# Will this change to a Trainium2 kernel pass its check?

The kernel runs 3 model parts in a row (pe, gru, lumina) on the 8 cores of one Trainium2 chip. It is written with Tile and Bass and kept as a source tree under src/, which a build step joins into one file. The check builds it, runs it in the instruction-level simulator with the race detector on, and compares the outputs with a reference. The source before the change passes.

## The change

~~~diff
--- a/src/lumina/layer.py
+++ b/src/lumina/layer.py
@@ -11,7 +11,7 @@
     def behind(self):
         self.k.x.off(self.k.sp, "nall")
         for key, pieces in self.loads[2:]:
-            self.k.stream.pieces(key, pieces, self.free, 4)
+            self.k.stream.pieces(key, pieces, self.free)
 class Angles:
     def __init__(self, k):
         self.batch, self.mark = enter.load_angles(k), None
--- a/src/lumina/mlp.py
+++ b/src/lumina/mlp.py
@@ -1,7 +1,8 @@
 from src.common import banks
 from src.common.names import ACT, ALU, P
 from src.lumina import mod, reduce
-from src.lumina.config import GATE_M, HC, INPUT_PARTS, KC, PARTS, TOKENS
+from src.common.warm import warm
+from src.lumina.config import GATE_M, HC, INPUT_PARTS, KC, OWN, PARTS, TOKENS
 BANKS_GATE, BANKS_UP, BANKS_DOWN, BANKS_SUM, BANKS_ROWS, BANK_SHIFT = (banks.of(n) for n in ("gate", "gated", "part2", "sum2", "rows2", "shift2"))
 AHEAD = 3
 def shift_columns(k, free):
@@ -72,6 +73,7 @@
     k.dve.after(k.dve, x2_mark)
     for spread in spreads[8:]:
         k.pe.after(*spread)
+    warm(k, BANKS_ROWS[0], 6)
     sums = [part_sums(k, half, chunks) for half, chunks in enumerate(PARTS)]
     for half, chunks in enumerate(PARTS):
         follow(half, sb.l_yn[:, P * chunks.start : P * chunks.stop], *output(k, half, sums[half]))
@@ -81,16 +83,25 @@
     groups = [slice(chunks.start + each * side, chunks.start + each * (side + 1)) for side in range(2)]
     return [(group, *reduce.sums(k, group, BANKS_SUM[2 * half + side])) for side, group in enumerate(groups)]
 def output(k, half, groups):
-    nc, sb, marks = k.nc, k.sb, []
+    nc, sb, marks, gated = k.nc, k.sb, [], []
+    for side, (group, total, mark) in enumerate(groups):
+        n, t = group.stop - group.start, sb.l_yt[:, group]
+        if side == 0:
+            k.dve.after(k.pe, mark)
+            gate = mod.vector(k, GATE_M, group.start, n).unsqueeze(2).broadcast_to([P, n, OWN])
+            gated.append((k.dve, k.dve.mark(nc.vector.tensor_mul(t, total, gate))))
+        else:
+            k.act.after(k.pe, mark)
+            for i in range(n):
+                inst = nc.scalar.activation(out=t[:, i], in_=total[:, i], func=ACT.Copy, scale=mod.vector(k, GATE_M, group.start + i))
+            gated.append((k.act, k.act.mark(inst)))
     for side, (line, copy) in enumerate(((k.act, nc.scalar.copy), (k.dve, nc.vector.tensor_copy))):
-        group, total, mark = groups[side]
-        n = group.stop - group.start
-        k.dve.after(k.pe, mark)
+        group, n = groups[side][0], groups[side][0].stop - groups[side][0].start
+        k.dve.after(*gated[side])
+        k.pe.after(k.dve, k.dve.mark(nc.vector.tensor_add(sb.l_y[:, group], sb.l_yt[:, group], sb.l_x2[:, group])))
         ps = sb.bank_bf(BANKS_ROWS[2 * half + side])[0:32, 0 : n * P]
         for i, m in enumerate(range(group.start, group.stop)):
-            gate, y = mod.vector(k, GATE_M, m), sb.l_y[:, m]
-            k.pe.after(k.dve, k.dve.mark(nc.vector.scalar_tensor_tensor(out=y, in0=total[:, i], scalar=gate, in1=sb.l_x2[:, m], op0=ALU.mult, op1=ALU.add)))
-            inst = nc.tensor.transpose(ps[:, i * P : (i + 1) * P], y, sb.k_ident[:, :])
+            inst = nc.tensor.transpose(ps[:, i * P : (i + 1) * P], sb.l_y[:, m], sb.k_ident[:, :])
         line.after(k.pe, k.pe.mark(inst))
         marks.append((line, line.mark(copy(sb.l_yn[:, P * group.start : P * group.stop], ps))))
     return marks
--- a/src/lumina/plan.py
+++ b/src/lumina/plan.py
@@ -64,6 +64,7 @@
     ("l_h2", V0 + 23296, (P, 12, 32), BF, "l_wo", "l_wo"),
     ("l_hid", V0 + 24064, (P, 4, 256), BF, "l_ff", "l_down"),
     ("l_sg", V0 + 26112, (P, 2, 256), F32, "l_ff", "l_ff"),
+    ("l_yt", V0 + 26112, (P, 12, 32), F32, "l_down", "end"),
     ("l_y", V0 + 29696, (P, 12, 32), BF, "l_down", "end"),
     ("l_yn", V0 + 30464, (32, 1536), BF, "l_down", "end"),
 )
~~~

## Review

The change touches layer.py, mlp.py and plan.py. What do the waits in src/lumina/mlp.py look like before the change, and which engines write the tiles of hidden?

~~~text
$ cat -n src/lumina/mlp.py | sed -n '1,80p'
1	from src.common import banks
2	from src.common.names import ACT, ALU, P
3	from src.lumina import mod, reduce
4	from src.lumina.config import GATE_M, HC, INPUT_PARTS, KC, PARTS, TOKENS
5	BANKS_GATE, BANKS_UP, BANKS_DOWN, BANKS_SUM, BANKS_ROWS, BANK_SHIFT = (banks.of(n) for n in ("gate", "gated", "part2", "sum2", "rows2", "shift2"))
6	AHEAD = 3
7	def shift_columns(k, free):
8	    nc, sb, ps = k.nc, k.sb, k.sb.bank(BANK_SHIFT)[:, 0 : 2 * HC]
9	    for pair in (*free, (k.dve, k.gains)):
10	        k.pe.after(*pair)
11	    for i, (key, w) in enumerate((("l_gate", sb.l_w_gate), ("l_up", sb.l_w_up))):
12	        for i_half in range(2):
13	            k.stream.wait(k.pe, f"{key}{i_half}")
14	        for j in range(HC):
15	            for c in range(KC):
16	                out = ps[:, HC * i + j : HC * i + j + 1]
17	                inst = nc.tensor.matmul(out, lhsT=w[:, c, j * P : (j + 1) * P], rhs=sb.l_sh2[:, c : c + 1], start=(c == 0), stop=(c == KC - 1))
18	    k.dve.after(k.pe, k.pe.mark(inst))
19	    return k.dve.mark(nc.vector.tensor_copy(sb.l_bgu[:, :], ps))
20	def hidden(k, shifted, past):
21	    nc, sb = k.nc, k.sb
22	    hid, half = {}, INPUT_PARTS[0].stop
23	    root = sb.l_rsall[:, :, :].rearrange("p r t -> p (r t)")
24	    k.act.after(k.dve, shifted)
25	    k.dve.after(k.dve, shifted)
26	    def products(w, ps, j, chunks):
27	        for c in chunks:
28	            inst = nc.tensor.matmul(ps, lhsT=w[:, c, j * P : (j + 1) * P], rhs=sb.l_h2all[:, :, c], start=(c == 0), stop=(c == KC - 1), skip_group_check=True)
29	        return inst
30	    pairs = [(j, *(sb.bank(banks_of[j])[:, 0:TOKENS] for banks_of in (BANKS_GATE, BANKS_UP))) for j in range(HC)]
31	    k.x.arrived(k.pe, "h2a")
32	    for j, gate, up in pairs:
33	        products(sb.l_w_gate, gate, j, range(half))
34	        if j == HC // 2:
35	            k.pe.after(*past)
36	        products(sb.l_w_up, up, j, range(half))
37	    k.x.arrived(k.pe, "h2b")
38	    k.x.arrived(k.dve, "root")
39	    for j, gate, up in pairs:
40	        sg, u = sb.l_sg[:, j % 2], sb.l_u[:, j % 2]
41	        k.dve.after(k.pe, k.pe.mark(products(sb.l_w_gate, gate, j, range(half, KC))))
42	        k.dve.after(k.dve, hid.get(j - 2))
43	        k.act.after(k.dve, k.dve.mark(nc.vector.tensor_mul(sg, gate, root)))
44	        silu = k.act.mark(nc.scalar.activation(out=sg, in_=sg, func=ACT.Silu, bias=sb.l_bgu[:, j : j + 1], scale=1.0))
45	        k.dve.after(k.pe, k.pe.mark(products(sb.l_w_up, up, j, range(half, KC))))
46	        k.dve.chain(nc.vector.tensor_mul(u, up, root))
47	        k.dve.after(k.act, silu)
48	        bias = sb.l_bgu[:, HC + j : HC + j + 1]
49	        hid[j] = k.dve.mark(nc.vector.scalar_tensor_tensor(out=sb.l_hid[:, j], in0=u, scalar=bias, in1=sg, op0=ALU.add, op1=ALU.mult))
50	    return hid
51	def run(k, x2_mark, shifted, past, follow):
52	    nc, sb = k.nc, k.sb
53	    hid = hidden(k, shifted, past)
54	    k.send_free = k.x.so_far()
55	    k.stream.wait(k.pe, "l_down")
56	    spreads = []
57	    def product(m, j):
58	        k.pe.after(k.dve, hid[j])
59	        w, out = sb.l_w_down[:, j, m * P : (m + 1) * P], sb.bank(BANKS_DOWN[m % 4])[:, 0:TOKENS]
60	        return nc.tensor.matmul(out, lhsT=w, rhs=sb.l_hid[:, j], start=(j == 0), stop=(j == HC - 1))
61	    for m in range(AHEAD):
62	        for j in range(HC - 1):
63	            product(m, j)
64	    for m in range(KC):
65	        ps = sb.bank(BANKS_DOWN[m % 4])[:, 0:TOKENS]
66	        if m >= 4:
67	            k.pe.after(*spreads[m - 4])
68	        for j in range(HC - 1 if m < AHEAD else 0, HC):
69	            inst = product(m, j)
70	        spreads.append(reduce.spread(k, m, ps, k.pe.mark(inst)))
71	        reduce.send(k, "ff", spreads, "h2b")
72	    k.dve.after(k.dve, x2_mark)
73	    for spread in spreads[8:]:
74	        k.pe.after(*spread)
75	    sums = [part_sums(k, half, chunks) for half, chunks in enumerate(PARTS)]
76	    for half, chunks in enumerate(PARTS):
77	        follow(half, sb.l_yn[:, P * chunks.start : P * chunks.stop], *output(k, half, sums[half]))
78	def part_sums(k, half, chunks):
79	    k.x.arrived(k.pe, f"ff{half}")
80	    each = reduce.count(half) // 2
~~~

The lines showed l_sg written by DVE and ACT and l_u written by DVE in hidden, and four l_down product banks. What does plan.py place at V0 + 26112 to V0 + 30464 and which lifetimes do the tiles have there?

~~~text
$ cat -n src/lumina/plan.py | sed -n '1,80p'
1	from src.common.names import BF, F32, P
2	from src.pe.plan import A0, W_DN
3	W0 = 68608
4	V0 = 4096
5	L0, L1 = A0, A0 + 29184 + 18048
6	ROWS = (
7	    ("l_w_qkv", W0, (P, 12, 576), BF, "down", "l_qkv"),
8	    ("l_w_o", W0 + 13824, (P, 2, 1536), BF, "down", "l_wo"),
9	    ("l_w_mod", W_DN, (P, 12, 1152), BF, "start", "qkv"),
10	    ("l_w_gate", W0 + 47616, (P, 12, 512), BF, "gru", "l_ff"),
11	    ("l_w_up", W0 + 59904, (P, 12, 512), BF, "gru", "l_ff"),
12	    ("l_w_down", W0 + 72192, (P, 4, 1536), BF, "gru", "l_down"),
13	    ("l_silu", 3264, (P, 12), BF, "start", "wo"),
14	    ("l_modown", 3296, (P, 9), F32, "start", "gru"),
15	    ("l_mod", 3360, (P, 8, 9), F32, "start", "end"),
16	    ("l_g1", 3648, (P, 12), F32, "start", "end"),
17	    ("l_g2", 3712, (P, 12), F32, "start", "end"),
18	    ("l_th", 3776, (P, 12), F32, "start", "gru"),
19	    ("l_c0", 3872, (P, 12), F32, "start", "gru"),
20	    ("l_nT", L0 + 25856, (P, 6, 32), BF, "l_in", "l_in"),
21	    ("l_cx", L0 + 26240, (P, 6, 32), F32, "l_in", "l_in"),
22	    ("l_sqx", L0 + 27008, (P, 6, 32), BF, "l_in", "l_in"),
23	    ("l_rx", L0 + 27392, (P, 2, 32), F32, "l_in", "l_in"),
24	    ("l_nall", L0 + 7680, (P, 8, 6, 32), BF, "up", "l_qkv"),
25	    ("l_sh", 3936, (P, 12), BF, "start", "end"),
26	    ("l_brow", W0 + 22272, (P, 576), BF, "gru", "l_qkv"),
27	    ("l_f0", L0 + 5120, (P, 576), F32, "gru", "l_in"),
28	    ("l_f1", L0 + 10752, (P, 576), F32, "gru", "l_in"),
29	    ("l_f2", L0 + 13056, (P, 576), F32, "gru", "l_in"),
30	    ("l_f3", L0 + 15360, (P, 576), F32, "gru", "l_in"),
31	    ("l_f4", L0 + 52480, (P, 576), F32, "gru", "l_in"),
32	    ("l_f5", W0 + 19968, (P, 576), F32, "gru", "l_in"),
33	    ("l_xT", L1, (P, 12, 32), BF, "l_in", "l_wo"),
34	    ("l_angx", W0 + 84480, (P, 8, 2, 32, 2), BF, "gru", "l_in"),
35	    ("l_angn", L0 + 7424, (P, 2, 2, 32), BF, "up", "l_in"),
36	    ("l_cosT", W0 + 86784, (P, 256), BF, "gru", "l_qkv"),
37	    ("l_sinT", W0 + 87296, (P, 256), BF, "gru", "l_qkv"),
38	    ("l_recv", V0, (P, 8, 384), BF, "l_in", "l_down"),
39	    ("l_h2all", V0 + 6144, (P, 8, 12, 32), BF, "l_in", "l_ff"),
40	    ("l_sq", V0 + 18432, (P, 3, 256), BF, "l_qkv", "l_qkv"),
41	    ("l_rs", V0 + 19968, (P, 3, 256), F32, "l_qkv", "l_qkv"),
42	    ("l_ln", V0 + 23040, (P, 3, 256), F32, "l_qkv", "l_qkv"),
43	    ("l_qg", V0 + 26112, (P, 3, 256), BF, "l_qkv", "l_qkv"),
44	    ("l_t1", V0 + 27648, (P, 3, 256), BF, "l_qkv", "l_qkv"),
45	    ("l_t2", V0 + 29184, (P, 3, 256), BF, "l_qkv", "l_qkv"),
46	    ("l_qa", W_DN + 19456, (P, 3, 256), BF, "gru", "l_att"),
47	    ("l_ka", W_DN + 20992, (P, 3, 256), BF, "gru", "l_att"),
48	    ("l_va", W_DN + 22528, (P, 2, 3, 66), BF, "gru", "l_att"),
49	    ("l_PT", V0 + 35328, (P, 3, 2, 256), BF, "l_att", "l_att"),
50	    ("l_mixt", V0 + 38400, (P, 2, 192), BF, "l_att", "l_att"),
51	    ("l_rec", V0 + 40448, (P, 3, 2), F32, "l_att", "l_att"),
52	    ("l_m2", V0 + 42496, (P, 6), BF, "l_att", "l_att"),
53	    ("l_mix", V0 + 42528, (P, 2, 256), BF, "l_in", "l_wo"),
54	    ("l_send", V0 + 43552, (P, 8, 12, 32), BF, "l_wo", "l_down"),
55	    ("l_x2", V0 + 18432, (P, 12, 32), F32, "l_wo", "l_down"),
56	    ("l_x2b", V0 + 19968, (P, 12, 32), BF, "l_wo", "l_wo"),
57	    ("l_c", V0 + 20736, (P, 12, 32), F32, "l_wo", "l_wo"),
58	    ("l_sq2", V0 + 22272, (P, 12, 32), BF, "l_wo", "l_wo"),
59	    ("l_rstd", V0 + 23040, (P, 2, 32), F32, "l_wo", "l_wo"),
60	    ("l_rsall", V0 + 33536, (P, 8, 32), F32, "l_in", "l_ff"),
61	    ("l_u", V0 + 19968, (P, 2, 256), F32, "l_ff", "l_ff"),
62	    ("l_sh2", 1312, (P, 12), BF, "start", "end"),
63	    ("l_bgu", 1280, (P, 8), F32, "start", "end"),
64	    ("l_h2", V0 + 23296, (P, 12, 32), BF, "l_wo", "l_wo"),
65	    ("l_hid", V0 + 24064, (P, 4, 256), BF, "l_ff", "l_down"),
66	    ("l_sg", V0 + 26112, (P, 2, 256), F32, "l_ff", "l_ff"),
67	    ("l_y", V0 + 29696, (P, 12, 32), BF, "l_down", "end"),
68	    ("l_yn", V0 + 30464, (32, 1536), BF, "l_down", "end"),
69	)
~~~

The change places l_yt at V0 + 26112 with 1536 bytes per partition, ending at V0 + 27648, over the l_ff tile l_sg and below l_y at V0 + 29696. Where in src/ are pieces, the stream waits and the module warm defined and used?

~~~text
$ grep -rnE 'def pieces|\.pieces\(|warm|def wait|stream\.wait' src
src/pe/first.py:2:from src.common.warm import warm
src/pe/first.py:85:    warm(k, project.BANK_SPARE, 3)
src/pe/norm.py:2:from src.common.warm import warm
src/pe/norm.py:33:    warm(k, spare, idle)
src/pe/output.py:41:            k.stream.wait(k.pe, f"w_o{i}")
src/pe/mlp.py:12:        k.stream.wait(k.pe, f"w_up{j // 4}")
src/pe/mlp.py:70:                    k.stream.wait(k.pe, f"w_dn{j // 4}")
src/pe/mlp.py:83:            k.stream.wait(k.pe, "w_dn_last")
src/gru/output.py:18:            k.stream.wait(k.pe, f"g_w_o{i}")
src/gru/layer.py:3:from src.common.warm import warm
src/gru/layer.py:10:            k.stream.pieces(key, parts, [(k.pe, mark), (k.pool, k.x2_moved), (k.dve, k.x2_read)])
src/gru/layer.py:28:        warm(k, banks.of("warm_gru"), 2)
src/gru/steps.py:38:        k.stream.wait(k.pe, f"g_w_back{i}")
src/gru/steps.py:68:        k.stream.wait(k.pe, f"g_w_in{i}")
src/schedule.py:6:from src.common.warm import warm
src/schedule.py:45:        k.x.to_first([y0.pieces(k, wide_rows, narrow_rows), y1.pieces(k, (4, sb.g_y1[0:32, 1], (k.act, last)))])
src/schedule.py:61:            k.x.to_first([y2[part].pieces(k, (0, rows, *ready))])
src/schedule.py:67:        k.x.to_first([y0_last.pieces(k, *last_rows), y1.pieces(k, (0, sb.g_y1[0:64, 0], *early_rows))])
src/schedule.py:70:        warm(k, banks.of("warm_wo2"), 10)
src/common/warm.py:1:def warm(k, bank, count):
src/common/banks.py:28:    ("warm_gru", (7,), "gru", "gru", ()),
src/common/banks.py:29:    ("shift", (7, 3), "gru", "gru", ("gate_z", "warm_gru")),
src/common/banks.py:35:    ("warm_in", (3,), "l_in", "l_in", ()),
src/common/banks.py:44:    ("warm_att", (7,), "l_att", "l_att", ("l_row",)),
src/common/banks.py:45:    ("early", (7,), "l_att", "l_att", ("l_row", "warm_att")),
src/common/banks.py:52:    ("warm_wo2", (6,), "l_wo", "l_wo", ("part", "shift2")),
src/common/stream.py:17:    def pieces(self, key, parts, free=(), most=LANES):
src/common/stream.py:24:            self.pieces(key, parts, free, most)
src/common/stream.py:25:    def wait(self, line, key):
src/common/results.py:8:    def pieces(self, k, *pieces):
src/lumina/output.py:3:from src.common.warm import warm
src/lumina/output.py:6:BANKS, BANKS_SUM, BANKS_NORM, BANK_SPARE = (banks.of(n) for n in ("part", "sum", "l_norm", "warm_wo2"))
src/lumina/output.py:11:        k.stream.wait(k.pe, f"l_w_o{i}")
src/lumina/output.py:48:    warm(k, BANK_SPARE, 3)
src/lumina/layer.py:10:            self.k.stream.pieces(key, pieces, self.free, 4)
src/lumina/layer.py:14:            self.k.stream.pieces(key, pieces, self.free, 4)
src/lumina/mlp.py:13:            k.stream.wait(k.pe, f"{key}{i_half}")
src/lumina/mlp.py:55:    k.stream.wait(k.pe, "l_down")
src/lumina/mod.py:21:        k.stream.wait(k.pe, f"l_mod{i}")
src/lumina/fold.py:13:            self.k.stream.wait(line, f"l_qkv{i}")
~~~

The change warms BANKS_ROWS[0] and leaves all bank tables as they were. Which physical banks do rows2, sum2, part2 and gate share, and what ranges do the rows declare?

~~~text
$ cat -n src/common/banks.py | sed -n '40,71p'
40	    ("l_max", (3, 4, 6), "l_att", "l_att", ()),
41	    ("l_out", (3, 4, 5), "l_att", "l_att", ("l_max",)),
42	    ("l_turn", (3, 4), "l_att", "l_att", ("l_max", "l_out")),
43	    ("l_row", (7, 2), "l_att", "l_att", ("l_score",)),
44	    ("warm_att", (7,), "l_att", "l_att", ("l_row",)),
45	    ("early", (7,), "l_att", "l_att", ("l_row", "warm_att")),
46	    ("part", (0, 1, 2, 6), "l_wo", "l_wo", ()),
47	    ("sum", (7, 0), "l_wo", "l_wo", ("part",)),
48	    ("rows1_early", (3,), "l_wo", "l_wo", ()),
49	    ("l_norm", (3, 4), "l_wo", "l_wo", ("rows1_early",)),
50	    ("down_late", (5,), "l_wo", "l_wo", ()),
51	    ("shift2", (6,), "l_wo", "l_wo", ("part",)),
52	    ("warm_wo2", (6,), "l_wo", "l_wo", ("part", "shift2")),
53	    ("rows0_late", (7,), "l_wo", "l_wo", ("sum",)),
54	    ("gate", (0, 2, 3, 5), "l_ff", "l_ff", ()),
55	    ("gated", (1, 6, 4, 7), "l_ff", "l_ff", ()),
56	    ("part2", (0, 1, 2, 6), "l_down", "l_down", ()),
57	    ("sum2", (3, 4, 2, 6), "l_down", "l_down", ("part2",)),
58	    ("rows2", (5, 7, 0, 1), "l_down", "l_down", ("part2",)),
59	)
60	def checked(rows):
61	    stage, table = STAGES.index, {}
62	    for i, (name, banks, first, last, _) in enumerate(rows):
63	        for other, others, a, b, _ in rows[:i]:
64	            meet = stage(first) <= stage(b) and stage(a) <= stage(last) and set(banks) & set(others)
65	            assert not meet or other in rows[i][4], (other, name)
66	        table[name] = banks
67	    return table
68	TABLE = checked(ROWS)
69	def of(name):
70	    banks = TABLE[name]
71	    return banks[0] if len(banks) == 1 else banks
~~~

The grep pointed to src/common/warm.py line 1 for warm. What does warm read and write, and does it wait on anything?

~~~text
$ cat -n src/common/warm.py | sed -n '1,30p'
1	def warm(k, bank, count):
2	    rhs = k.sb.k_mats[:, :, :].rearrange("p a b -> p (a b)")
3	    for _ in range(count):
4	        k.nc.tensor.matmul(k.sb.bank(bank), lhsT=k.sb.k_ident[:, :], rhs=rhs, start=True, stop=True)
~~~

The grep pointed to src/common/stream.py lines 17 to 25 for pieces with a default most=LANES. How are the lanes and semaphores chosen, and how are their counts waited on?

~~~text
$ cat -n src/common/stream.py | sed -n '1,60p'
1	LANES = 6
2	class Stream:
3	    def __init__(self, tc, sp):
4	        self.sp = sp
5	        self.sems = [tc.alloc_semaphore(f"stream_{i}") for i in range(LANES)]
6	        self.count = 0
7	        self.at = {}
8	    def push(self, key, out, in_, free=(), most=LANES):
9	        i, lane = self.count, self.count % LANES
10	        if i >= most:
11	            self.arrived(self.sp, i - most)
12	        for line, mark in free:
13	            self.sp.after(line, mark)
14	        self.sp.e.dma_start(out=out, in_=in_).then_inc(self.sems[lane], 16)
15	        self.at[key] = i
16	        self.count += 1
17	    def pieces(self, key, parts, free=(), most=LANES):
18	        for i, (out, in_) in enumerate(parts):
19	            self.push((key, i), out, in_, free, most)
20	        self.at[key] = self.count - 1, len(parts)
21	    def each(self, loads, most, chunks, free=()):
22	        for key, out, in_ in loads:
23	            parts = [(out[:, i : i + chunks], in_[:, i : i + chunks]) for i in range(0, out.shape[1], chunks)]
24	            self.pieces(key, parts, free, most)
25	    def wait(self, line, key):
26	        last, count = self.at[key] if isinstance(self.at[key], tuple) else (self.at[key], 1)
27	        for i in range(max(last - count + 1, last - LANES + 1), last + 1):
28	            self.arrived(line, i)
29	    def arrived(self, line, i):
30	        lane, value = i % LANES, 16 * (i // LANES + 1)
31	        name = f"stream_{lane}"
32	        if line.seen.get(name, 0) < value:
33	            line.e.wait_ge(self.sems[lane], value)
34	            line.seen[name] = value
~~~

With most=LANES piece i waits for piece i-6 on the same lane. mlp.py calls reduce.spread, reduce.send and reduce.sums, whose bodies are unseen. Which engines write l_send and the sum banks there, and what shape does sums return?

~~~text
$ grep -rnE . src/lumina/reduce.py
1:from src.common.names import P
2:from src.lumina import mod
3:from src.lumina.config import OWN, PARTS
4:def count(part):
5:    return PARTS[part].stop - PARTS[part].start
6:def spread(k, m, ps, mark):
7:    dst, src = k.sb.l_send[:, :, m], ps.rearrange("p (s t) -> p s t", t=OWN)
8:    line, copy = ((k.act, k.nc.scalar.copy), (k.dve, k.nc.vector.tensor_copy))[m % 2]
9:    line.after(k.pe, mark)
10:    k.x.departed(line, k.send_free)
11:    return line, line.mark(copy(dst, src))
12:def send(k, key, spreads, behind):
13:    for i, chunks in enumerate(PARTS):
14:        if len(spreads) == chunks.stop:
15:            for line, mark in spreads[-2:]:
16:                k.pool.after(line, mark)
17:            dst = k.sb.l_recv[:, :, :].rearrange("p r (m t) -> p r m t", t=OWN)[:, :, chunks].rearrange("p r m t -> p r (m t)")
18:            k.x.scatter(f"{key}{i}", dst, k.sb.l_send[:, :, chunks].rearrange("p s m t -> p s (m t)"), (k.pool, behind))
19:def total(k, key, part, bank):
20:    k.x.arrived(k.pe, f"{key}{part}")
21:    return sums(k, PARTS[part], bank)
22:def sums(k, chunks, bank):
23:    cols, n = slice(chunks.start * OWN, chunks.stop * OWN), (chunks.stop - chunks.start) * OWN
24:    ps = k.sb.bank(bank)[:, 0:n]
25:    for r in range(8):
26:        inst = k.nc.tensor.matmul(ps, lhsT=k.sb.k_ident[:, :], rhs=k.sb.l_recv[:, r, cols], start=(r == 0), stop=(r == 7))
27:    return ps.rearrange("p (m t) -> p m t", t=OWN), k.pe.mark(inst)
28:def gated(k, key, part, bank, which, out):
29:    sums, mark = total(k, key, part, bank)
30:    gate = mod.vector(k, which, PARTS[part].start, count(part)).unsqueeze(2).broadcast_to([P, count(part), OWN])
31:    k.dve.after(k.pe, mark)
32:    return k.dve.chain(k.nc.vector.tensor_mul(out, sums, gate))
~~~

The grep pointed to src/schedule.py for to_first and the warm calls, with its body still unseen. What does it order around the final layer, the late loads and the results?

~~~text
$ cat -n src/schedule.py | sed -n '1,80p'
1	from concourse import mybir
2	from src.common import banks, tables
3	from src.common.names import P
4	from src.common.results import Rows
5	from src.common.sections import passage
6	from src.common.warm import warm
7	from src.gru import layer as gru
8	from src.gru.output import rows as rows_of
9	from src.lumina import enter, fold, project
10	from src.lumina import layer as lumina
11	from src.lumina import mlp as mlp_of_lumina
12	from src.lumina.config import PARTS
13	from src.pe import layer as pe
14	from src.pe import mlp
15	def run(k):
16	    with k.tc.manual_schedule(engines={mybir.EngineType.SP}):
17	        stages(k)
18	def stages(k):
19	    sb = k.sb
20	    y0, y0_last, y1 = Rows(k, "y0", 10, 768), Rows(k, "y0_last", 10, 256), Rows(k, "y1", 6, 768)
21	    y2 = [Rows(k, f"y2{i}", 2, P * (chunks.stop - chunks.start)) for i, chunks in enumerate(PARTS)]
22	    with passage(k, "all", [row[0] for row in sb.rows], (y0,), (y1, y0_last, *y2)):
23	        y, entry, angles = pe.run(k)
24	        angles.spread(k)
25	        ones, folded, y0_rows = enter.blank(k), fold.Fold(k), mlp.RowsOf(k, y, banks.of("rows0"))
26	        weights = lumina.Late(k)
27	        g, late = gru.run(k, entry, weights.beside, folded, angles.make)
28	        x, free = enter.norm_and_send(k, g, late, lambda: y0_rows.turn(range(3)))
29	        weights.behind()
30	        folded.scale()
31	        folded.weights()
32	        last = rows_of(k, sb.l_xT[:, 0:6], (k.dve, x), banks.of("rows1_late"), sb.g_y1[:, 1], k.act)
33	        y0_rows.turn(range(3, 6))
34	        wide, narrow = y0_rows.copy(slice(0, 768))
35	        for line, mark in free:
36	            k.pe.after(line, mark)
37	        project.seed(k, folded, (0,))
38	        seventh = mlp.LateChunk(k, 7, banks.of("down_last"), [(k.act, last)])
39	        seventh.some(20)
40	        k.pe.after(k.act, narrow)
41	        project.seed(k, folded, (1,))
42	        blanked = enter.blank_rows(k)
43	        k.x.arrived(k.pool, "nall")
44	        wide_rows, narrow_rows = (0, sb.pe_y0n[:, 0, 0:768], (k.act, wide)), (8, sb.pe_y0n[0:32, 1, 0:768], (k.act, narrow))
45	        k.x.to_first([y0.pieces(k, wide_rows, narrow_rows), y1.pieces(k, (4, sb.g_y1[0:32, 1], (k.act, last)))])
46	        turns, v = project.run(k, folded, angles.mark, ones, seventh.some)
47	        early, shifted, early_rows = gru.Early(k, g), [], []
48	        k.pe.after(k.pool, blanked)
49	        mixed = lumina.weigh_heads(k, turns, v, early, lambda: mlp.output_chunk(k, y, 7, seventh.ps, seventh.mark))
50	        sixth = mlp.LateChunk(k, 6, banks.of("down_late"), [mixed[2]])
51	        def send_early():
52	            free = (k.act, k.act.n), (k.dve, k.dve.n)
53	            early.make()
54	            early.keep()
55	            sixth.some(8)
56	            mark = early.rows()
57	            shifted.append(mlp_of_lumina.shift_columns(k, free))
58	            k.pe.after(*mark)
59	            early_rows.append(mark)
60	        def send_rows(part, rows, *ready):
61	            k.x.to_first([y2[part].pieces(k, (0, rows, *ready))])
62	            y2[part].sent(k)
63	        x2 = lumina.middle(k, x, send_early, sixth.some)
64	        mlp.output_chunk(k, y, 6, sixth.ps, sixth.mark)
65	        wide, narrow = mlp.late_rows(k, y, banks.of("rows0_late"))
66	        last_rows = (0, sb.pe_y0n[:, 0, 768:1024], (k.act, wide)), (8, sb.pe_y0n[0:32, 1, 768:1024], (k.act, narrow))
67	        k.x.to_first([y0_last.pieces(k, *last_rows), y1.pieces(k, (0, sb.g_y1[0:64, 0], *early_rows))])
68	        for out in (y1, y0_last):
69	            out.sent(k)
70	        warm(k, banks.of("warm_wo2"), 10)
71	        tables.use(k, tables.SILU)
72	        y0.arrived(k, k.sp)
73	        k.x.arrived(k.sp, "h2b")
74	        mlp_of_lumina.run(k, x2, shifted[0], (k.act, narrow), send_rows)
75	        k.x.departed(k.pool, k.x.so_far())
76	    y0.store(k, k.outs[0], slice(0, 768), (k.nc.sync,) * 2)
77	    with passage(k, "wide", (), (y1, y0_last)):
78	        for out in (y1, y0_last):
79	            out.arrived(k, k.sp)
80	    y1.store(k, k.outs[1])
~~~

The new activation passes a column of l_mod as scale with func Copy and no bias, and use of an AP scale elsewhere in the kernel is unseen. Which activation calls in src/ use a scale that is not a number, or func ACT.Copy?

~~~text
$ grep -rnE 'activation\(|tables\.|ACT\.Copy' src
src/pe/output.py:88:    tables.use(k, tables.GELU)
src/pe/layer.py:21:    tables.use(k, tables.GATES)
src/pe/layer.py:68:    tables.use(k, tables.GATES)
src/pe/mlp.py:9:    return k.nc.scalar.activation(out=k.sb.pe_hid[:, j, cols], in_=ps, func=ACT.Gelu_apprx_tanh, bias=vectors.col(k, "pe_b_up", j), scale=1.0)
src/pe/project.py:34:        inst = nc.scalar.activation(out=sb.w_qkvg[:, :, c], in_=sb.w_qkv[:, :, c], func=ACT.Copy, scale=sb.v_gaf[:, c : c + 1])
src/pe/project.py:53:    s.raw[i, which] = k.act.mark(nc.scalar.activation(out=sb.pe_qb[:, i % 2, which, 0:n], in_=ps, func=ACT.Identity, bias=sb.v_cqk[:, which : which + 1], scale=1.0))
src/pe/attention.py:118:    tables.use(k, tables.ATTENTION)
src/gru/layer.py:34:    tables.use(k, tables.ATTENTION)
src/gru/steps.py:48:    sig_r = k.act.mark(nc.scalar.activation(out=sb.g_r[:, :], in_=rx[:, 0:EACH], func=ACT.Sigmoid))
src/gru/steps.py:56:    sig_z = k.act.mark(nc.scalar.activation(out=sb.g_z[:, :], in_=z[:, 0:EACH], func=ACT.Sigmoid))
src/gru/steps.py:58:    tanh = k.act.mark(nc.scalar.activation(out=sb.g_n[:, :], in_=sb.g_t[:, :], func=ACT.Tanh))
src/schedule.py:71:        tables.use(k, tables.SILU)
src/common/norm.py:14:    m = k.act.mark(nc.scalar.activation(out=ln, in_=k.sb.bank(bank)[:, 0:n], func=ACT.Ln, scale=1.0 / width, bias=eps))
src/common/norm.py:16:    m = k.act.mark(nc.scalar.activation(out=rstd, in_=ln, func=ACT.Exp, scale=-0.5))
src/common/norm.py:40:        inst = nc.vector.tensor_mul(self.sq, self.c, self.c) if self.line is k.dve else nc.scalar.activation(out=self.sq, in_=self.c, func=ACT.Square)
src/common/norm.py:60:    squared = k.act.mark(nc.scalar.activation(out=sq, in_=c, func=ACT.Square))
src/common/softmax.py:43:    ring.read[u] = (k.act, k.act.mark(nc.scalar.activation(out=probs, in_=ps, func=ACT.Exp, scale=scale)))
src/lumina/mlp.py:44:        silu = k.act.mark(nc.scalar.activation(out=sg, in_=sg, func=ACT.Silu, bias=sb.l_bgu[:, j : j + 1], scale=1.0))
src/lumina/project.py:25:    return raw, k.act.mark(nc.scalar.activation(out=sb.l_sq[:, i], in_=ps, func=ACT.Square))
src/lumina/mod.py:13:    k.pool.after(k.act, k.act.mark(nc.scalar.activation(out=sb.l_th[:, :], in_=cond, func=ACT.Tanh, scale=0.5)))
src/lumina/fold.py:18:        inst = k.nc.scalar.activation(out=self.first[c][:, :], in_=k.sb.l_w_qkv[:, c], func=ACT.Copy, scale=k.sb.l_g1[:, c : c + 1])
src/lumina/enter.py:22:    squared = k.act.mark(nc.scalar.activation(out=sb.l_sqx[:, :, :], in_=sb.l_cx[:, :, :], func=ACT.Square))
src/lumina/attention.py:26:        probs[h] = k.act.mark(nc.scalar.activation(out=sb.l_PT[:, h].rearrange("p t n -> p (t n)"), in_=ps, func=ACT.Exp, scale=SCALE))
~~~

Copy with a tensor scale already stands at pe/project.py line 34 and fold.py line 18. l_yt could clash with PE or GRU rows live in l_down or end. Which rows outside the lumina plan carry these late stages?

~~~text
$ grep -rnE '"(l_ff|l_down|end|l_wo)"\)' src
src/pe/plan.py:11:    ("w_dn_last", W_DN, (P, 32, 2 * P), BF, "att", "l_wo"),
src/pe/plan.py:38:    ("pe_x2", A0, (P, 8, 160), F32, "up", "l_wo"),
src/pe/plan.py:50:    ("pe_hid", A0 + 29184, (P, 32, 160), BF, "wo", "l_wo"),
src/pe/plan.py:51:    ("pe_y0", A0 + 19200, (P, 8, 160), BF, "down", "l_wo"),
src/pe/plan.py:52:    ("pe_y0n", A0 + 21760, (P, 2, 1024), BF, "down", "l_wo"),
src/gru/plan.py:8:    ("g_w_o", W0 + 55296, (P, 6, 768), BF, "down", "l_wo"),
src/gru/plan.py:12:    ("g_hT", G0 + 1920, (P, 6, 7, 32), BF, "down", "l_wo"),
src/gru/plan.py:18:    ("g_b_o", G0 + 11520, (1, 768), BF, "down", "l_wo"),
src/gru/plan.py:23:    ("g_y1", W_DN + 16384, (P, 2, 768), BF, "gru", "l_wo"),
src/gru/plan.py:24:    ("g_yT", A0 + 17664, (P, 6, 64), BF, "gru", "l_wo"),
src/common/stages.py:1:STAGES = ("start", "qkv", "att", "wo", "up", "down", "gru", "gru_out", "l_in", "l_qkv", "l_att", "l_wo", "l_ff", "l_down", "end")
src/common/consts.py:5:    ("k_mats", 0, (P, 4, P), BF, "start", "end"),
src/common/consts.py:6:    ("k_minus", 1024, (P, P), BF, "start", "end"),
src/common/consts.py:7:    ("k_neghalf", 3200, (P, 1), F32, "start", "end"),
src/common/consts.py:8:    ("k_eps", 3232, (P, 2), F32, "start", "end"),
src/common/consts.py:9:    ("k_32th", 3968, (P, 1), BF, "start", "end"),
src/common/vectors.py:17:    ("v_cols", 2048, (P, P), F32, "start", "end"),
src/common/vectors.py:18:    ("v_bols", 2560, (P, 8), F32, "start", "end"),
src/common/vectors.py:19:    ("v_bdls", 2592, (P, 8), F32, "start", "end"),
src/common/vectors.py:20:    ("v_ba", 2624, (P, 8), BF, "start", "end"),
src/common/vectors.py:21:    ("v_ga", 1536, (P, 8), BF, "start", "end"),
src/common/vectors.py:22:    ("v_gaf", 1568, (P, 8), F32, "start", "end"),
src/common/vectors.py:23:    ("v_cqk", 2656, (P, 2), F32, "start", "end"),
src/common/vectors.py:24:    ("v_st", 1600, (P, 3, 2, 6), F32, "start", "end"),
src/common/vectors.py:25:    ("v_mv", 1760, (P, 3, 2), F32, "start", "end"),
src/common/vectors.py:26:    ("v_rs", 3840, (P, 3), F32, "start", "end"),
src/lumina/mlp.py:55:    k.stream.wait(k.pe, "l_down")
src/lumina/plan.py:8:    ("l_w_o", W0 + 13824, (P, 2, 1536), BF, "down", "l_wo"),
src/lumina/plan.py:10:    ("l_w_gate", W0 + 47616, (P, 12, 512), BF, "gru", "l_ff"),
src/lumina/plan.py:11:    ("l_w_up", W0 + 59904, (P, 12, 512), BF, "gru", "l_ff"),
src/lumina/plan.py:12:    ("l_w_down", W0 + 72192, (P, 4, 1536), BF, "gru", "l_down"),
src/lumina/plan.py:15:    ("l_mod", 3360, (P, 8, 9), F32, "start", "end"),
src/lumina/plan.py:16:    ("l_g1", 3648, (P, 12), F32, "start", "end"),
src/lumina/plan.py:17:    ("l_g2", 3712, (P, 12), F32, "start", "end"),
src/lumina/plan.py:25:    ("l_sh", 3936, (P, 12), BF, "start", "end"),
src/lumina/plan.py:33:    ("l_xT", L1, (P, 12, 32), BF, "l_in", "l_wo"),
src/lumina/plan.py:38:    ("l_recv", V0, (P, 8, 384), BF, "l_in", "l_down"),
src/lumina/plan.py:39:    ("l_h2all", V0 + 6144, (P, 8, 12, 32), BF, "l_in", "l_ff"),
src/lumina/plan.py:53:    ("l_mix", V0 + 42528, (P, 2, 256), BF, "l_in", "l_wo"),
src/lumina/plan.py:54:    ("l_send", V0 + 43552, (P, 8, 12, 32), BF, "l_wo", "l_down"),
(54 lines in all)
~~~

No PE or GRU row printed passes l_wo except constants. warm writes all 512 columns of bank 5, and gate wrote columns 0 to 255. What do LateChunk and output_chunk read from bank 5, and what orders PE after them?

~~~text
$ cat -n src/pe/mlp.py | sed -n '30,108p'
30	        k.act.after(k.pe, parts[part])
31	        gelu(k, j, slice(0, FIRST), out)
32	    for _ in range(HC // 4):
33	        take_early()
34	    k.pe.after(*ready)
35	    for j in range(HC):
36	        ps = sb.bank(BANKS[j % 4])[:, 0 : OWN - FIRST]
37	        k.pe.after(k.act, act.get(j - 4))
38	        for c in range(KC):
39	            inst = product(k, j, c, ps, sb.pe_h2, c == 0)
40	        k.act.after(k.pe, k.pe.mark(inst))
41	        act[j] = k.act.mark(gelu(k, j, slice(FIRST, OWN), ps))
42	        if early:
43	            take_early()
44	        if j % 4 == 3:
45	            k.up_done[j // 4] = k.pe.n
46	    return act
47	def move_residual(k, mark, cols):
48	    k.pool.after(k.dve, mark)
49	    bias = k.sb.v_bdls[:, :].unsqueeze(2).broadcast_to([P, KC, cols.stop - cols.start])
50	    k.x2_moved = k.pool.mark(k.nc.gpsimd.tensor_add(k.sb.pe_x2[:, :, cols], k.sb.pe_x2e[:, :, cols], bias))
51	def output_chunk(k, y, m, ps, mark):
52	    k.dve.after(k.pe, mark)
53	    y[m] = k.dve.mark(
54	        k.nc.vector.scalar_tensor_tensor(
55	            out=k.sb.pe_y0[:, m], in0=ps, scalar=vectors.col(k, "pe_ls_m", m), in1=k.sb.pe_x2[:, m], op0=ALU.mult, op1=ALU.add
56	        )
57	    )
58	def down(k, act, follow):
59	    nc, sb = k.nc, k.sb
60	    y = {}
61	    k.dve.after(k.pool, k.x2_moved)
62	    for m in range(NOW):
63	        ps = sb.bank(BANKS_DOWN[m % 4])[:, 0:OWN]
64	        k.pe.after(k.act, act[HC // 2])
65	        k.pe.after(k.dve, y.get(m - 4))
66	        for j in range(HC):
67	            if m == 0:
68	                k.pe.after(k.act, act[j])
69	                if j % 4 == 0:
70	                    k.stream.wait(k.pe, f"w_dn{j // 4}")
71	            inst = nc.tensor.matmul(ps, lhsT=sb.w_dn[:, j, m * P : (m + 1) * P], rhs=sb.pe_hid[:, j], start=(j == 0), stop=(j == HC - 1))
72	        output_chunk(k, y, m, ps, k.pe.mark(inst))
73	        follow(m, y[m])
74	    k.down_done = k.pe.n
75	    return y
76	class LateChunk:
77	    def __init__(self, k, m, bank, free=()):
78	        self.k, self.free, self.next = k, free, 0
79	        self.ps, self.cols = k.sb.bank(bank)[:, 0:OWN], slice((m - NOW) * P, (m - NOW + 1) * P)
80	    def some(self, count=HC):
81	        k = self.k
82	        if not self.next:
83	            k.stream.wait(k.pe, "w_dn_last")
84	            for pair in self.free:
85	                k.pe.after(*pair)
86	        for j in range(self.next, min(self.next + count, HC)):
87	            inst = k.nc.tensor.matmul(self.ps, lhsT=k.sb.w_dn_last[:, j, self.cols], rhs=k.sb.pe_hid[:, j], start=(j == 0), stop=(j == HC - 1), skip_group_check=True)
88	        self.next += count
89	        if self.next >= HC:
90	            self.mark = k.pe.mark(inst)
91	class RowsOf:
92	    def __init__(self, k, y, banks):
93	        self.k, self.y = k, y
94	        self.a, self.b = k.sb.bank_bf(banks[0]), k.sb.bank_bf(banks[1])[0:32]
95	    def turn(self, chunks):
96	        k, sb = self.k, self.k.sb
97	        for m in chunks:
98	            k.pe.after(k.dve, self.y[m])
99	            k.nc.tensor.transpose(self.a[:, m * P : (m + 1) * P], sb.pe_y0[:, m, 0:P], sb.k_ident[:, :])
100	            inst = k.nc.tensor.transpose(self.b[:, m * P : (m + 1) * P], sb.pe_y0[:, m, P:OWN], sb.k_ident[:, :])
101	        self.turned = k.pe.mark(inst)
102	    def copy(self, cols):
103	        k, sb = self.k, self.k.sb
104	        k.act.after(k.pe, self.turned)
105	        wide = k.act.mark(k.nc.scalar.copy(sb.pe_y0n[:, 0, cols], self.a[:, cols]))
106	        return wide, k.act.mark(k.nc.scalar.copy(sb.pe_y0n[0:32, 1, cols], self.b[:, cols]))
107	def late_rows(k, y, bank):
108	    nc, sb, n = k.nc, k.sb, (KC - NOW) * P
~~~

Earlier readers of bank 5 before down_late are covered only in part by lines that were read. Does the check agree that the changed kernel passes?

## Verdict

1. The change adds l_yt, splits gating between DVE and ACT, warms bank 5, and widens the stream in behind() from 4 to 6 pieces.
2. Memory: l_yt covers V0+26112 to V0+27648 (12*32*4 = 1536). l_hid ends at 26112 (24064+2048) and l_y starts at 29696. The printed PE and GRU rows with late stages end at l_wo. l_sg shares bytes: mlp.py line 58 makes PE wait for hid[j], the last reader of l_sg, and both DVE and ACT wait for later PE marks.
3. Gating: DVE waits for gated[side], the ACT mark included, before tensor_add; PE waits for the add before the transposes. ACT gates before its copy, so no cycle appears. l_mod reaches ACT through shifted (line 24), behind the gains wait at line 10.
4. Copy with a tensor scale stands at pe/project.py line 34 and fold.py line 18.
5. Warm: bank 5 held gate j=3, read by DVE before hid[3]. down_late used columns 0 to 159 and PE waited past it. Transposes overwrite it on the same engine. Older readers are likely ordered by send_early's marks; this is the least closed point.
6. Stream: at most=6, stream.py line 11 waits for piece i-6, on the same lane, before the next increment. Free marks and off("nall") stay.
7. The heaviest risk, l_yt over l_sg, is ordered, so the kernel passes.

Forecast: passes.

## The check

~~~text
tile_stack_pe_gru_lumina.py: 47 modules, 2420 lines
Relative error of output 0 in the simulator: 2.944e-03
Relative error of output 1 in the simulator: 4.072e-03
Relative error of output 2 in the simulator: 4.547e-03
1 passed
~~~

## What the pass rests on

The check passed with output errors of 2.944e-03, 4.072e-03 and 4.547e-03, which agrees with the verdict but does not show which wait carries it. Does the kernel fail when DVE no longer waits for the ACT gating before it adds the second group of l_yt?

The wait k.dve.after(*gated[side]) at side 1 makes DVE wait for the ACT activations that write the second group of l_yt, before tensor_add reads that group. In the lines read, no other wait leads from this ACT mark to the DVE add: the only earlier DVE wait on PE in output is for the sums of side 0. Without it, DVE should read l_yt while ACT has yet to write it, over bytes of l_sg, and the two accesses are unordered.

~~~diff
--- a/src/lumina/mlp.py
+++ b/src/lumina/mlp.py
@@ -97,7 +97,8 @@
             gated.append((k.act, k.act.mark(inst)))
     for side, (line, copy) in enumerate(((k.act, nc.scalar.copy), (k.dve, nc.vector.tensor_copy))):
         group, n = groups[side][0], groups[side][0].stop - groups[side][0].start
-        k.dve.after(*gated[side])
+        if side == 0:
+            k.dve.after(*gated[side])
         k.pe.after(k.dve, k.dve.mark(nc.vector.tensor_add(sb.l_y[:, group], sb.l_yt[:, group], sb.l_x2[:, group])))
         ps = sb.bank_bf(BANKS_ROWS[2 * half + side])[0:32, 0 : n * P]
         for i, m in enumerate(range(group.start, group.stop)):
~~~

The build should pass and the simulated run should fail on l_yt at the tensor_add of side 1 in output: likely a RaceCondition between DVE and ACT, or else a read of bytes last written through l_sg.

~~~text
tile_stack_pe_gru_lumina.py: 47 modules, 2421 lines
E   concourse.bass_interp.WorkerFailure: Worker process crashed during simulation: 1 (exit code 1), 2 (exit code 1), 3 (exit code 1), 4 (exit code 1), 5 (exit code 1), 6 (exit code 1), 7 (exit code 1)
E   Worker 1 raised RuntimeError: Attempt to read data for sbuf tensor timed_kernel/l_yt_235 (id: 147) accessed memory that's potentially conflicting with
E     - timed_kernel/l_sg_234 (debug: Some(OpDebugInfo(OpDebugInfoData { op_name: None, tensorizer_id: None, filename: Some("tile_stack_pe_gru_lumina.py"), lineno: Some(38), bass_funcname: Some("common_arena__Arena.__init__"), kernel_name: Some("test_tile_stack_pe_gru_lumina:timed_kernel"), 
E    [len(self.mem_ids) = 149]
E   caused by RuntimeError: in instruction I-6622: OpDebugInfo(OpDebugInfoData { op_name: None, tensorizer_id: None, filename: Some("tile_stack_pe_gru_lumina.py"), lineno: Some(1355), bass_funcname: Some("lumina_mlp__output"), kernel_name: Some("test_tile_stack_pe_gru_lumina:timed_kernel"), 
E   (The other workers' errors are in this exception's `raised`, and on stderr.)
1 failed
~~~

## Why

In output of src/lumina/mlp.py, ACT writes the side 1 group of l_yt and DVE reads it in tensor_add; k.dve.after(*gated[side]) puts that read behind ACT's mark. The changed kernel passed with this wait. With it removed at side 1, the run failed: a read of l_yt met bytes last written through l_sg, which plan.py places at the same offset. The runs do not isolate the reuse of l_sg's bytes behind hid[j], the warm matmuls in bank 5, or the stream limit of six. In the versions that passed, each value that one engine computed in output and another engine read there was read behind a wait on the writer's mark; the version without the side 1 wait failed.

Read before the verdict: src/lumina/mlp.py:1-80, src/lumina/plan.py:1-80, src/common/banks.py:40-71, src/common/warm.py:1-30, src/common/stream.py:1-60, src/schedule.py:1-80, src/pe/mlp.py:30-108.
